# Will this change to a Trainium2 kernel pass its check?

The kernel runs 3 model parts in a row (pythia1b, helium, granmoe) on the 8 cores of one Trainium2 chip. It is written with Tile and Bass and kept as a source tree under src/, which a build step joins into one file. The check builds it, runs it in the instruction-level simulator with the race detector on, and compares the outputs with a reference. The source before the change passes.

## The change

~~~diff
--- a/src/granmoe/body.py
+++ b/src/granmoe/body.py
@@ -32,6 +32,6 @@
     finish.residual(k, 6)
 def late_rows(k):
     p_finish.open_late(k, (5, 0))
-    warm_wide(k, 6, 7, k.a["w_down"][:, 0, :512])
+    warm_wide(k, 6, 3, k.a["w_down"][:, 0, :512])
     k.pieces_late = p_finish.rows_late(k, (5, 0))
 
--- a/src/schedule.py
+++ b/src/schedule.py
@@ -48,6 +48,8 @@
         section.finish(f"bank{bank.number}", *bank.free)
     section.finish("x w_v w_q w_k h_a h_m w_up", k.up_done)
     section.finish("w_gate h_up_lo h_up_hi h_in0 h_in1 recv_b0 recv_b1", k.gate_up_done)
+    section.finish("rows_8 rows_1 row_trig trig_raw rope_tab rope_tmp junk q_t k_t v_r probs probs_t", k.gate_up_done)
+    section.finish("g_wq g_wk g_wv f_tmp send_b h_sq recv_early own_early fold_tmp", k.gate_up_done)
     section.finish("k_past", k.keys_read)
     section.finish("hid_a", k.hid_ready[0, 7])
     section.finish("mix_t", k.mixed)
@@ -113,6 +115,7 @@
     early = exchange.Job("rows_early", [row_transfer(k.a["piece_early"], k.a["rows_early"])], (k.piece_early, arrival(k, "gated")))
     exchange.to_root(k, [early])
 def end_of_layer_two(k):
+    k.pe.wait_ge(k.counts["pe"].sem, 9999)
     take(h_body.down_lane(k, 0))
     h_body.send_lane(k, 0)
 def layer_three(k):
~~~

## Review

The diff changes a warm_wide argument from 7 to 3, adds two section.finish lines, and adds a wait for 9999 on the semaphore of counts["pe"]. Where are end_of_layer_two, wait_ge, counts and 9999 set and used in src?

~~~text
$ grep -rnE 'end_of_layer_two|wait_ge|counts\[|counts =|9999|k\.pe\b|late_rows|def warm_wide' src
src/schedule.py:26:        end_of_layer_two(k)
src/schedule.py:115:def end_of_layer_two(k):
src/schedule.py:123:    g_body.late_rows(k)
src/common/warm.py:5:        k.pe.matmul(k.a.f32(bank, P, P), k.a["ident"], k.a["ones"], start=True, stop=True)
src/common/warm.py:6:def warm_wide(k, count, bank, moving):
src/common/warm.py:9:        k.pe.matmul(k.a.f32(bank, P, 512), k.a["ident"], moving, start=True, stop=True)
src/common/kit.py:12:        self.counts = {name: Count(self, "count_" + name) for name in ENGINES}
src/common/kit.py:25:        return self.counts[engine].mark(inst)
src/common/kit.py:31:        return self.counts[engine].now()
src/common/order.py:57:        ends = [k.counts[name].now() for name in self.ends if k.counts[name].value]
src/common/order.py:76:            engine.wait_ge(mark.sem, mark.value)
src/common/vectors.py:36:        last = k.pe.transpose(out[:, j, :rows], source[:, j, :], k.a["ident"][:rows, :rows])
src/common/vectors.py:43:    k.hold(k.pe, k.small["gains"].now())
src/common/vectors.py:52:    k.hold(k.pe, k.small["biases"].now())
src/common/vectors.py:55:    k.pe.transpose(single, k.a["rows_1"], k.a["ident"][:4, :4])
src/common/vectors.py:56:    return k.done("pe", k.pe.matmul(_trig_row(k, bank), k.a["ones"][:1, :], k.a["row_trig"], start=True, stop=True))
src/common/fold.py:5:        last = k.pe.matmul(out, k.a["ident"], recv[:, r, :], start=False, stop=r == CORES - 1, skip_group_check=True)
src/common/fold.py:21:    k.hold(k.pe, *ready)
src/common/fold.py:26:            last = k.pe.transpose(out[:, j, :], own[:, j, tokens], k.a["ident"])
src/common/exchange.py:37:                k.pool.wait_ge(mark.sem, mark.value)
src/pythia1b/spread.py:9:    k.hold(k.pe, k.normed[n])
src/pythia1b/spread.py:15:        last = k.pe.transpose(out[:, d % 2, n * P : (n + 1) * P], x[:, d // LANES, d % LANES, :], k.a["ident"])
src/pythia1b/mlp.py:9:    k.hold(k.pe, k.loaded[f"w_up{d // 4}"], k.h_m_ready[d])
src/pythia1b/mlp.py:11:    return k.pe.matmul(out, cols, k.a["h_m"][:, d, tokens_of(half)], start=start, stop=d == TILES - 1, skip_group_check=True)
src/pythia1b/mlp.py:41:        k.hold(k.pe, k.loaded[name], ready)
src/pythia1b/mlp.py:43:        last = k.pe.matmul(out, cols, moving, start=start and n == 0, stop=n == len(parts) - 1, skip_group_check=not start)
src/pythia1b/project.py:11:    k.hold(k.pe, k.h_a_ready[d], k.loaded[f"w_v{d // 8}"])
src/pythia1b/project.py:15:        k.v_last = k.pe.matmul(out, k.a["h_a"][:, d, n * P : (n + 1) * P], w[:, d, :], start=d == 0 and n != 1, stop=d == TILES - 1, skip_group_check=True)
src/pythia1b/project.py:18:    k.hold(k.pe, k.loaded[f"{name}{d // 8}"])
src/pythia1b/project.py:22:        last = k.pe.matmul(k.a.f32(bank + e, P, T), w[:, d, e * P : (e + 1) * P], k.a["h_a"][:, d, :], start=d == 0, stop=d == TILES - 1)
src/pythia1b/rope.py:5:    k.hold(k.pe, ready)
src/pythia1b/rope.py:6:    return k.done("pe", k.pe.matmul(k.a.f32(bank, 64, T), k.a["turn"], k.a[name][0:64, 0, :], start=True, stop=True))
src/pythia1b/finish.py:13:    k.hold(k.pe, k.small["rest"].now())
src/pythia1b/finish.py:19:        inst = k.pe.matmul(tokens, x, k.a["ident"][rows, rows], start=step == steps[0], stop=last, skip_group_check=True)
src/pythia1b/finish.py:40:        k.pe.matmul(out, k.a["ident"][:LATE, :LATE], lane(k.a["x_own"][:LATE, 1, :]), start=True, stop=False, skip_group_check=True)
src/pythia1b/finish.py:41:        k.pe.matmul(out, k.a["pick_biases"][:, :LATE], lane(k.a["rows_2"][:3]), start=False, stop=False, skip_group_check=True)
src/pythia1b/finish.py:43:    k.hold(k.pe, arrival(k, "part_late"))
src/pythia1b/finish.py:48:            last = k.pe.matmul(k.a.f32(bank, LATE, P), parts, k.a["ident"], start=False, stop=r == CORES - 1, skip_group_check=True)
src/pythia1b/attend.py:9:    k.hold(k.pe, *k.turned, k.q_made[1], k.k_made[1])
src/pythia1b/attend.py:12:        k.pe.matmul(out, k.a["q_t"][:, e, n * P : keys], k.a["k_t"][:, e, :keys], start=e == 0, stop=False)
(77 lines in all)
~~~

The lines place warm_wide in src/common/warm.py and show end_of_layer_two called from schedule.py line 26 and late_rows from line 123. The list was cut at 40 of 77. What does schedule.py do in order, and which sections does the diff extend?

~~~text
$ cat -n src/schedule.py | sed -n '1,80p'
1	from src.common import consts, exchange, store, vectors
2	from src.common.exchange import arrival, row_transfer, sent
3	from src.common.kit import take
4	from src.common.shapes import OWN
5	from src.granmoe import body as g_body
6	from src.granmoe import finish as g_finish
7	from src.granmoe import load as g_load
8	from src.granmoe import prepare
9	from src.granmoe import project
10	from src.helium import body as h_body
11	from src.helium import load as h_load
12	from src.pythia1b import load, norm, prompt, second
13	def run(k):
14	    with k.open("constants", ends=("pool",)):
15	        consts.emit(k)
16	        norm.constants(k)
17	        prepare.constants(k)
18	    with k.open("first") as section:
19	        layer_one(k)
20	        layer_two(k)
21	        finish_first(k, section)
22	        store.rows_landed(k, section, "rows_b")
23	    store.prompt_b(k)
24	    with k.open("second") as section:
25	        forget_first(k)
26	        end_of_layer_two(k)
27	        layer_three(k)
28	        store.rows_landed(k, section, "rows_early")
29	        section.finish("rows_h0", k.pieces_h[0])
30	        section.finish("rows_h1", k.pieces_h[1])
31	        section.finish("g_part recv_z", k.part_z)
32	        section.finish("g_rows", k.residual_kept)
33	        section.finish("rows_late", *k.pieces_late)
34	    store.prompt_early(k)
35	    stored(k, "rows_h0", store.helium_0)
36	    stored(k, "rows_h1", store.helium_1)
37	    stored(k, "rows_late", store.prompt_late)
38	    with k.open("final"):
39	        g_finish.fold(k, 1)
40	        exchange.all_sent(k)
41	    store.decoded(k)
42	def finish_first(k, section):
43	    section.finish("hid_b", k.keys_read)
44	    section.finish("h_hid h_root", k.joined[6])
45	    section.finish("w_o w_down recv_x", k.now("pe"))
46	    section.finish("h_down", k.now("pe"), *k.stream.marks("h_down"))
47	    for bank in k.banks[:4]:
48	        section.finish(f"bank{bank.number}", *bank.free)
49	    section.finish("x w_v w_q w_k h_a h_m w_up", k.up_done)
50	    section.finish("w_gate h_up_lo h_up_hi h_in0 h_in1 recv_b0 recv_b1", k.gate_up_done)
51	    section.finish("k_past", k.keys_read)
52	    section.finish("hid_a", k.hid_ready[0, 7])
53	    section.finish("mix_t", k.mixed)
54	    section.finish("own_b", k.folded_b)
55	    section.finish("f_q f_k f_v", k.weights_folded)
56	    section.finish("keys_t", k.keys_repeated)
57	    section.finish("recv_y0 recv_y1", k.h_in_ready[1, 7])
58	    section.finish("y_last", k.kept)
59	    section.finish("v_past v_stage0 v_stage1 v_stage2 v_stage3", k.values_made)
60	    section.finish("recv_z", k.parts_cleared)
61	    section.finish("g_x g_mix", k.cleared)
62	    section.finish("x_own", k.small["rest"].now())
63	    section.finish("rows_2", k.small["biases"].now())
64	    section.finish_loads("g_wo")
65	    section.finish("send_h", k.now("act"))
66	def forget_first(k):
67	    k.hid_ready, k.joined = {key: None for key in k.hid_ready}, [None] * 7
68	    k.mixed = k.folded_early = k.keys_repeated = k.cleared = k.kept = None
69	def stored(k, rows, out):
70	    with k.open(rows) as section:
71	        store.rows_landed(k, section, rows)
72	    out(k)
73	def layer_one(k):
74	    for sp_half, act_half in zip(load.prompt(k, 0), load.prompt(k, 1)):
75	        k.stream.load(k.sp, *sp_half)
76	        k.stream.load(k.act, *act_half)
77	    vectors.load_gains(k)
78	    vectors.load_small(k)
79	    k.stream.feed(load.projections(k) + load.up(k) + load.out(k))
80	    vectors.load_own(k)
~~~

The earlier lines show order.py line 76 issuing wait_ge on a mark, and Count objects built at kit.py line 12. The diff's section.finish calls reach this file. What do finish, now and hold do in order.py?

~~~text
$ cat -n src/common/order.py | sed -n '1,80p'
1	from typing import NamedTuple
2	ENGINES = ("pe", "act", "dve", "pool", "sp")
3	class Mark(NamedTuple):
4	    sem: object
5	    value: int
6	    section: str | None
7	class Count:
8	    def __init__(self, k, name, step=1):
9	        self.k, self.sem, self.step, self.value = k, k.tc.alloc_semaphore(name), step, 0
10	    def mark(self, inst):
11	        inst.then_inc(self.sem, self.step)
12	        self.value += self.step
13	        return self.now()
14	    def now(self):
15	        return Mark(self.sem, self.value, self.k.section.name)
16	class Bank:
17	    def __init__(self, number):
18	        self.number, self.free = number, ()
19	class Past(dict):
20	    def __missing__(self, name):
21	        return None
22	class Section:
23	    def __init__(self, k, name, ends):
24	        self.k, self.name, self.ends, self.finished = k, name, ends, {}
25	    def finish(self, names, *marks):
26	        for name in names.split():
27	            self.finished[name] = marks
28	    def finish_loads(self, names):
29	        for name in names.split():
30	            self.finished[name] = self.k.stream.marks(name)
31	    def __enter__(self):
32	        k = self.k
33	        assert k.section is None
34	        k.section, k.seen = self, {}
35	        for count in k.all_counts():
36	            count.value = 0
37	        for bank in k.banks:
38	            bank.free = ()
39	        k.a.touched.clear()
40	        k.loaded = Past()
41	        self.done = {}
42	        k.tc.no_sync_barrier()
43	        self.critical = k.tc.tile_critical(name=self.name, done=self.done)
44	        self.critical.__enter__()
45	        return self
46	    def __exit__(self, kind, value, trace):
47	        k = self.k
48	        if kind is None:
49	            self.list_done()
50	        k.section = None
51	        stop = self.critical.__exit__(kind, value, trace)
52	        if kind is None:
53	            k.tc.no_sync_barrier()
54	        return stop
55	    def list_done(self):
56	        k = self.k
57	        ends = [k.counts[name].now() for name in self.ends if k.counts[name].value]
58	        lists = {(m.sem, m.value): [] for marks in self.finished.values() for m in marks}
59	        free = {f"bank{b.number}": b.free for b in k.banks}
60	        for name in sorted(k.a.touched):
61	            marks = self.finished.get(name) or free.get(name) or ends
62	            for mark in marks:
63	                assert mark.section == self.name, f"{name}: finished at a mark of section {mark.section}"
64	                lists.setdefault((mark.sem, mark.value), []).append(k.a.whole(name))
65	        for c in k.all_counts():
66	            if c.value:
67	                lists.setdefault((c.sem, c.value), [])
68	        self.done.update(lists)
69	def hold(k, engine, marks):
70	    for mark in marks:
71	        if mark is None:
72	            continue
73	        assert mark.section in (None, k.section.name), f"a mark of section {mark.section} is waited for in {k.section.name}"
74	        key = (id(engine), id(mark.sem))
75	        if k.seen.get(key, 0) < mark.value:
76	            engine.wait_ge(mark.sem, mark.value)
77	            k.seen[key] = mark.value
~~~

order.py lines 69 to 77 show that hold skips marks whose value is already seen, while the new wait_ge goes straight to the engine; finish only stores the given marks under each name. Hazards: a PE wait with no matching increments, a rejected wait value, and released tiles read after gate_up_done. How does lib/concourse define wait_ge and limit its value?

~~~text
$ grep -rnE 'def wait_ge|def wait_eq|MAX_SEM|max_sem|SEMAPHORE_MAX|sem_max|wait_value|deadlock|Deadlock' lib/concourse
(library or docs, not printed)
~~~

schedule.py lines 42 to 65 show that finish_first listed marks for named tiles, and names left out fall back to a bank's free marks, if any, else to ends in order.py line 61. The diff now gives 21 more names gate_up_done. Where is gate_up_done set, and where are these tiles created and touched?

~~~text
$ grep -rnE 'gate_up_done|rows_8|rows_1\b|row_trig|trig_raw|rope_tab|rope_tmp|junk|recv_early|own_early|fold_tmp|f_tmp|send_b|h_sq' src
src/schedule.py:50:    section.finish("w_gate h_up_lo h_up_hi h_in0 h_in1 recv_b0 recv_b1", k.gate_up_done)
src/schedule.py:93:    second.down_early(k, range(0, 16, 2))
src/schedule.py:109:    exchange.signal(k, "gated", k.gate_up_done)
src/common/vectors.py:5:GAINS = {"rows_8": (("g_a", 0), ("b_a", 2), ("g_m", 4), ("b_m", 6), ("b_up", 8))}
src/common/vectors.py:6:BIASES = {"rows_1": (("b_q", 0), ("b_k", 2)), "rows_2": (("b_v", 0), ("b_o", 1), ("b_down", 2))}
src/common/vectors.py:23:        k.small["biases"].mark(k.sp.dma_start(out=k.a["row_trig"][:, n, :], in_=k.ins["granmoe_" + name][:, :]))
src/common/vectors.py:26:        k.small["trig"].mark(k.sp.dma_start(out=k.a["trig_raw"][:, n], in_=v))
src/common/vectors.py:44:    return k.done("pe", _transposed(k, "rows_8", 8, _turned(k, bank)[0]))
src/common/vectors.py:55:    k.pe.transpose(single, k.a["rows_1"], k.a["ident"][:4, :4])
src/common/vectors.py:56:    return k.done("pe", k.pe.matmul(_trig_row(k, bank), k.a["ones"][:1, :], k.a["row_trig"], start=True, stop=True))
src/common/vectors.py:73:        by_token = k.a["rope_tab"][:32, which, :].rearrange("e (p j) -> e j p", j=TOKENS)
src/common/vectors.py:74:        made = k.done("dve", k.dve.transpose(by_token, k.a["trig_raw"][:, which]))
src/common/vectors.py:77:    k.tables_made = k.done("dve", k.dve.tensor_copy(k.a["rope_tab"][32:], k.a["rope_tab"][:32]))
src/common/fold.py:9:    tmp = k.a["fold_tmp"][:, :, :width]
src/common/norms.py:6:def triple_on_act(k, triple, sums, rows, junk):
src/common/norms.py:8:    k.settle("act", k.act.activation(junk, rows, ACT.Identity, accum_out=sums))
src/common/norms.py:10:    return k.done("act", k.act.activation(junk, rows, ACT.Square, bias=mean, scale=-1.0, accum_out=squares))
src/pythia1b/norm.py:18:    rest1 = triple_on_act(k, stats[:, 1, 12:15], k.a["act_sums"][:, 0:1], x[:, 1, HALF_ROW:], k.a["junk"][:, :HALF_ROW])
src/pythia1b/rope.py:8:    tab, tmp, v = k.a["rope_tab"], k.a["rope_tmp"], k.a[name][0:64, 0, :]
src/pythia1b/plan.py:17:    ("trig_raw", "act", 9216, (32, 2, T // 32, 32), BF16, "front", "qk"),
src/pythia1b/plan.py:18:    ("junk", "act", 12288, (P, 2048), BF16, "front", "front"),
src/pythia1b/plan.py:23:    ("rope_tab", "act", 16896, (64, 2, T), BF16, "front", "attend"),
src/pythia1b/plan.py:24:    ("rope_tmp", "act", 18432, (64, 2, T), F32, "attend", "attend"),
src/pythia1b/plan.py:26:    ("send_b", "act", 21504, (P, TILES, HALF), BF16, "down_b", "down_a"),
src/pythia1b/plan.py:32:    ("recv_early", "act", 16896, (P, 8, 2 * EARLY), BF16, "down_b", "gate_up"),
src/pythia1b/plan.py:36:    ("own_early", "const", 4864, (P, 2, EARLY), BF16, "gate_up", "singles"),
src/pythia1b/plan.py:37:    ("fold_tmp", "act", 12288, (P, 2, 2 * EARLY), F32, "down_b", "decode"),
src/pythia1b/plan.py:44:    ("rows_8", "const", 4096, (9, 1024), BF16, "front", "front"),
src/pythia1b/plan.py:45:    ("rows_1", "const", 352, (4, P), BF16, "front", "front"),
src/pythia1b/finish.py:31:    return _add(k, "b", lane, bank, k.a["fold_tmp"][:, 0, :HALF], opened)
src/pythia1b/finish.py:34:    take(sum_parts(k, k.a["recv_early"]))
src/pythia1b/finish.py:35:    return [_add(k, "early", j, bank, k.a["fold_tmp"][:, 0, j * EARLY : (j + 1) * EARLY], opened) for j in range(2)][-1]
src/pythia1b/second.py:21:            mlp.down_tiles(k, [d], 1, slice(0, HALF), 4 + i % 4, k.a["send_b"][:, d : d + 1, :])
src/pythia1b/second.py:22:        exchange.scatter(k, f"part_b{lane}", lane_of(k.a["send_b"], lane), k.a[f"recv_b{lane}"], k.now("act"))
src/pythia1b/second.py:39:def down_early(k, tiles):
src/pythia1b/second.py:43:    exchange.scatter(k, "part_early", both_lanes(k.a["send_early"]), k.a["recv_early"], k.now("act"), arrival(k, "y1"))
src/granmoe/plan.py:15:    ("f_tmp", "act", 53248, (P, 2, TILES * HEAD), F32, "front", "up"),
src/granmoe/plan.py:23:    ("row_trig", "const", 1472, (1, 2, 32), BF16, "front", "front"),
src/granmoe/prepare.py:42:    k.hold(k.pool, k.gate_up_done)
src/granmoe/prepare.py:45:    k.hold(k.dve, k.gate_up_done)
(49 lines in all)
~~~

The wait_ge definition was lost in 252 matches, so those lines did not show it. The src lines show gate_up_done held on pool and dve at prepare.py lines 42 and 45, and fold_tmp with last stage decode. Where does lib/concourse define the wait, and does it check its value against a limit?

~~~text
$ grep -rnE 'def wait_ge|def wait_op|def _wait|def alloc_semaphore|wait.*(65535|32767|4095|0xffff|1 << 1)|sem.*(65535|32767|4095|0xffff|1 << 1)|assert .*wait_value|MAX.*SEM.*VAL|max.*sem.*val' lib/concourse
(library or docs, not printed)
~~~

The earlier lines show Count.mark at order.py lines 10 to 13 adding step 1 to count_pe. Whether the PE semaphore can reach 9999 depends on how often this happens and on what else adds to it. Which lines mark pe, and which raise, clear or add to semaphores?

~~~text
$ grep -rnE 'done\("pe"|settle\("pe"|then_inc|sem_clear|sem_inc|\.clear\(|sem_add|Count\(|gate_up_done =|all_counts' src
src/schedule.py:86:    project.clear(k)
src/common/kit.py:12:        self.counts = {name: Count(self, "count_" + name) for name in ENGINES}
src/common/kit.py:16:        self.small = {name: Count(self, "small_" + name, step=16) for name in ("gains", "trig", "biases", "rest")}
src/common/kit.py:18:    def all_counts(self):
src/common/stream.py:6:        self.slots = [Count(k, f"stream_{n}", step=16) for n in range(SLOTS)]
src/common/order.py:11:        inst.then_inc(self.sem, self.step)
src/common/order.py:35:        for count in k.all_counts():
src/common/order.py:39:        k.a.touched.clear()
src/common/order.py:65:        for c in k.all_counts():
src/common/vectors.py:44:    return k.done("pe", _transposed(k, "rows_8", 8, _turned(k, bank)[0]))
src/common/vectors.py:56:    return k.done("pe", k.pe.matmul(_trig_row(k, bank), k.a["ones"][:1, :], k.a["row_trig"], start=True, stop=True))
src/common/fold.py:6:    return k.done("pe", last)
src/common/fold.py:27:        turned.append(k.done("pe", last))
src/common/exchange.py:10:        self.total, self.own = 0, k.pool.remote_dma_broadcast_local_sem_inc
src/common/exchange.py:18:    port.total = inst.ins.remote_sem_inc()
src/common/exchange.py:44:                k.pool.sem_inc(port.arrived, port.total)
src/common/exchange.py:46:                k.pool.sem_inc(port.sent, port.own - sent)
src/common/exchange.py:59:    port.total = inst.ins.remote_sem_inc()
src/pythia1b/spread.py:16:    return k.done("pe", last)
src/pythia1b/mlp.py:17:    return k.done("pe", last)
src/pythia1b/mlp.py:27:            yield k.done("pe", last)
src/pythia1b/mlp.py:51:            k.hold(k.act, k.done("pe", last))
src/pythia1b/rope.py:6:    return k.done("pe", k.pe.matmul(k.a.f32(bank, 64, T), k.a["turn"], k.a[name][0:64, 0, :], start=True, stop=True))
src/pythia1b/prompt.py:36:                k.v_filled = k.done("pe", k.v_last)
src/pythia1b/prompt.py:39:                k.q_filled = k.done("pe", last)
src/pythia1b/prompt.py:43:    k.k_filled = k.done("pe", last)
src/pythia1b/finish.py:20:    return k.done("pe", inst)
src/pythia1b/finish.py:50:        k.hold(on, k.done("pe", last))
src/pythia1b/attend.py:13:    return k.done("pe", k.pe.matmul(out[:, n * P : keys], k.a["ident"], k.a["causal"], start=False, stop=True))
src/pythia1b/attend.py:36:    k.hold(k.dve, k.done("pe", last))
src/pythia1b/attend.py:47:    k.hold(k.act, k.done("pe", last))
src/granmoe/project.py:26:    k.hold(k.dve, k.done("pe", last), k.cleared)
src/granmoe/project.py:37:    k.hold(k.act, k.done("pe", last))
src/granmoe/project.py:50:    return k.done("pe", last)
src/granmoe/finish.py:11:    k.hold(k.dve, k.done("pe", last))
src/granmoe/finish.py:20:    k.hold(k.dve, k.done("pe", last))
src/granmoe/prepare.py:29:    k.keys_read = k.done("pe", last)
src/granmoe/attend.py:18:    return k.done("pe", last)
src/granmoe/attend.py:41:    summed = k.done("pe", last)
src/granmoe/attend.py:42:    weighed = k.done("pe", k.pe.matmul(new, k.a["pick_new"], p[: NEW + 1, LANES - 1, :], start=True, stop=True))
(47 lines in all)
~~~

In lib/concourse the grep pointed to bass_primitives_rust.pyi lines 198 and 206, tile_rust.pyi line 734 and tile.py line 868; no printed line checks a wait value. In src the printed PE marks stand at done calls. Does bass_primitives_rust.pyi state a limit or refusal for wait_ge?

~~~text
$ cat -n lib/concourse/bass_primitives_rust.pyi | sed -n '180,240p'
(library or docs, not printed)
~~~

The callers in schedule.py decide what runs behind the new wait and what still uses the newly released tiles. What order do layer_one, layer_two and end_of_layer_two emit, and where is gate_up_done fixed?

~~~text
$ cat -n src/schedule.py | sed -n '80,135p'
80	    vectors.load_own(k)
81	    k.stream.feed(g_load.projections(k) + g_load.keys(k))
82	    prompt.projections(k, prompt.front(k))
83	    k.stream.feed(h_load.gate(k) + h_load.up_low(k), k.k_filled)
84	    prompt.attention_and_up(k)
85	    k.hold(k.pool, k.softmax_done)
86	    project.clear(k)
87	    second.up_first_half(k)
88	    k.stream.feed(h_load.up_high(k), k.up_done)
89	    second.down_second_half(k)
90	    second.turn_keys(k)
91	    k.folded_b = [second.gather_half_b(k, lane) for lane in range(2)][-1]
92	    prepare.repeat_keys(k)
93	    second.down_early(k, range(0, 16, 2))
94	    second.send_early(k)
95	    second.turn_half_b(k, second.RESIDUAL_BANK)
96	    halves = [row_transfer(k.a["piece_b"][:, n, :], k.a["rows_b"][:, n]) for n in range(2)]
97	    exchange.to_root(k, [exchange.Job("rows_b", halves, (*k.pieces_b, arrival(k, "y1")))])
98	    k.stream.feed(h_load.down(k) + g_load.output(k), arrival(k, "y1"), sent(k, "y1"), sent(k, "part_early"))
99	    project.keep_residual(k)
100	    prepare.load_library(k)
101	    h_body.squares(k, 0)
102	    h_body.squares(k, 1)
103	def layer_two(k):
104	    h_body.inputs(k)
105	    exchange.signal(k, "read", k.kept, *k.squared, k.h_in_ready[1, 7])
106	    h_body.gate_and_up(k)
107	    k.stream.feed(g_load.values(k), k.folded_early, k.h_in_ready[1, 7], *k.squared, k.kept, k.keys_read, sent(k, "rows_b"))
108	    prepare.sort_values(k)
109	    exchange.signal(k, "gated", k.gate_up_done)
110	    prepare.clear_parts(k)
111	    h_body.down_first(k)
112	    exchange.gather(k, "x", k.a["send_x"], k.a["recv_x"], k.shared, arrival(k, "read"))
113	    early = exchange.Job("rows_early", [row_transfer(k.a["piece_early"], k.a["rows_early"])], (k.piece_early, arrival(k, "gated")))
114	    exchange.to_root(k, [early])
115	def end_of_layer_two(k):
116	    take(h_body.down_lane(k, 0))
117	    h_body.send_lane(k, 0)
118	def layer_three(k):
119	    lane_1 = h_body.down_lane(k, 1)
120	    take(lane_1, 2)
121	    g_body.decode(k, lane_1)
122	    second.send_late(k, k.late_parts, arrival(k, "gated"))
123	    g_body.late_rows(k)
124	    z = exchange.Job("z", [(lambda rank: k.a["recv_z"][:, rank, :], k.a["g_part"])], (k.part_z,), from_root=False)
125	    rows = [from_first_columns(k, f"rows_h{n}", k.pieces_h[n]) for n in range(2)]
126	    exchange.to_root(k, [*rows, z, from_first_columns(k, "rows_late", *k.pieces_late)])
127	def from_first_columns(k, rows, *ready):
128	    return exchange.Job(rows, [row_transfer(k.a[rows][:, :OWN], k.a[rows])], ready, from_root=False)
~~~

The stub gives wait_ge no limit in its lines 206 to 212. schedule.py line 106 calls gate_and_up, lines 111 to 114 work on after it, and end_of_layer_two opens with down_lane. Open: a build check on the value. Do the docs speak of a wait never met or of the largest semaphore value?

~~~text
$ grep -rnE 'wait[^.]{0,60}(never|hang|stuck|forever|for ever)|(largest|maximum|max|range|bits?)[^.]{0,40}semaphore|semaphore[^.]{0,60}(largest|maximum|bits|at most|up to|limit|overflow)|wait value|unreachable' docs
(library or docs, not printed)
~~~

A second open point is whether Tile keeps the bare wait: the earlier grep pointed to tile.py line 868, the function _wait_kept. Do the lines around it drop, alter or refuse a wait issued inside a critical section, or one whose value exceeds the increments?

~~~text
$ cat -n lib/concourse/tile.py | sed -n '845,920p'
(library or docs, not printed)
~~~

A third open point is the early release at gate_up_done, whose mark must follow the last use of the 21 tiles in section first. The calls at schedule.py lines 104, 106 and 111 go to helium/body. Which of those tiles does src/helium/body.py use, and after which line is gate_up_done set?

~~~text
$ cat -n src/helium/body.py | sed -n '1,80p'
1	from src.common import exchange
2	from src.common.exchange import arrival, sent
3	from src.common.fold import to_rows
4	from src.common.shapes import EARLY
5	from src.helium import down, gate_up, norm
6	from src.pythia1b import finish
7	DOWN_BANKS = (0, 1, 2, 3)
8	EARLY_BANK, ROOT_BANK = 1, 7
9	LAST_BANK = 7
10	def squares(k, lane):
11	    norm.squares(k, lane, sent(k, "part_b0"), sent(k, "part_b1"))
12	def inputs(k):
13	    k.h_in_ready = {}
14	    for lane in range(2):
15	        norm.scale_input(k, lane)
16	    norm.add_squares(k)
17	def gate_and_up(k):
18	    k.joined, k.gated = [None] * 7, [None] * 7
19	    k.act.preload_act_table_set("natural_log_exp_and_others")
20	    opened = finish.residual(k, "early", EARLY_BANK)
21	    filled = gate_up.together(k, (0, 1, 2))
22	    k.folded_early = finish.fold_early(k, EARLY_BANK, opened)
23	    norm.root(k, ROOT_BANK)
24	    k.act.preload_act_table_set("silu_and_others")
25	    gate_up.scale(k, 0, filled)
26	    gate_up.scale(k, 1, filled)
27	    for f in range(4):
28	        gate_up.join(k, f)
29	        gate_up.scale(k, f + 2, filled if f == 0 else gate_up.single(k, f + 2))
30	    early_rows(k)
31	    gate_up.join(k, 4)
32	    gate_up.join(k, 5)
33	    gate_up.scale(k, 6, gate_up.single(k, 6))
34	    gate_up.join(k, 6)
35	    k.gate_up_done = k.now("pe")
36	def early_rows(k):
37	    (k.piece_early,) = to_rows(k, k.a["own_early"], [(slice(0, EARLY), k.a["piece_early"])], EARLY_BANK, ("act",), k.folded_early)
38	def down_first(k):
39	    for d in range(3):
40	        down.product(k, d, DOWN_BANKS[d], range(6))
41	    for d in range(8):
42	        bank = LAST_BANK if d == 7 else DOWN_BANKS[d % 4]
43	        down.keep_part(k, d, bank, down.product(k, d, bank, range(6, 7) if d < 3 else range(7)), "act")
44	def down_lane(k, lane):
45	    for n, d in enumerate(range(8 + lane, 16, 2)):
46	        bank = DOWN_BANKS[n % 4]
47	        down.keep_part(k, d, bank, down.product(k, d, bank, range(7)), "dve" if n % 2 else "act")
48	        yield
49	def send_lane(k, lane):
50	    send = exchange.lane_of(k.a["send_h"], lane)
51	    exchange.scatter(k, f"part_h{lane}", send, k.a[f"recv_h{lane}"], k.now("act"), k.now("dve"), arrival(k, "gated"))
~~~

body.py line 35 sets gate_up_done from the PE count, after fold_early at line 22 and early_rows at line 30. The docs page 02-tile.md line 161 speaks of counts listed as done, and tile.py lines 868 to 878 concern kept collective semaphores; neither was seen to refuse the wait. Does the changed kernel stop at the wait for 9999?

## Verdict

1. The change passes 3 instead of 7 to warm_wide, releases 21 tiles at gate_up_done, and puts a PE wait for 9999 on count_pe at the start of end_of_layer_two.
2. schedule.py lines 24 to 26 call that function first in section second after forget_first. order.py lines 35 and 36 set each count's value to 0 on entering it, and lines 10 to 13 add the count's step per mark, 1 for count_pe.
3. Before, down_lane (body.py lines 44 to 48) began without this wait. hold (order.py lines 69 to 77) waits for marks that were made; the new call bypasses it and names no mark.
4. PE marks printed from src stand on PE instructions, and those of this section follow the wait in PE order. PE would have to run past the wait to raise its own count. The count carried over from section first, if not cleared, likely lies far below 9999. PE stops, and the products of layer_three with it.
5. A refusal of the value stays open: the stub of wait_ge shows no limit, and docs line 161 concerns listed done counts.
6. Early release: gate_up_done is a PE mark after fold_early and early_rows, but later users of the 21 tiles and the DMA reads of send_b were not all read, so a data race stays open and weighs less. The bank and order of warm_wide were not worked through either.
7. The wait that nothing can meet weighs most: deadlock.

Forecast: deadlock.

## The check

~~~text
tile_stack_pythia1b_helium_granmoe.py: 42 modules, 1699 lines
E   concourse.bass_interp.DeadlockException: Deadlock detected!
Core 5 deadlocked waiting for Sem101 (count_pe), sem=105 is_ge 107 in I-6983
Core 5 deadlocked waiting for Sem101 (count_pe), sem=105 is_ge 10104 in I-6963
Core 5 deadlocked waiting for Sem101 (count_pe), sem=105 is_ge 106 in I-6973
Core 5 deadlocked waiting for Sem102 (count_act), sem=108 is_ge 110 in I-6995
Core 5 deadlocked waiting for Sem144 (arrived_rows_h0), sem=0 is_ge 80 in I-6492
(cores stuck: [0, 1, 2, 3, 4, 5, 6, 7]; every core's waits and its program are in check.log)
1 failed
~~~

## Finding the cause

The run deadlocked, as the answer said, and all eight cores were stuck; core 5 names count_pe at 105 with a wait for 10104, so the printed wait is 9999 plus 105. Does the kernel pass with that wait gone and the releases and the 3 in warm_wide kept?

The message names count_pe: core 5 has it at 105 and waits for 10104 in I-6963. 10104 less 105 is 9999, the literal that the change adds in end_of_layer_two (schedule.py), so the value is likely rebased on the 105 left from section first. order.py lines 10 to 13 raise the count by step 1 at each mark, and the new wait stands ahead of down_lane in end_of_layer_two, so PE stops before the section's marks on PE that follow. The printed waits for 106 and 107 are 105 plus 1 and 105 plus 2, marks that likely lie behind the stopped PE instruction; count_act and arrived_rows_h0 likely starve in turn. The line that set this off is k.pe.wait_ge; the finish lines and the 3 in warm_wide are not named by the message.

~~~diff
--- a/src/schedule.py
+++ b/src/schedule.py
@@ -115,7 +115,6 @@
     early = exchange.Job("rows_early", [row_transfer(k.a["piece_early"], k.a["rows_early"])], (k.piece_early, arrival(k, "gated")))
     exchange.to_root(k, [early])
 def end_of_layer_two(k):
-    k.pe.wait_ge(k.counts["pe"].sem, 9999)
     take(h_body.down_lane(k, 0))
     h_body.send_lane(k, 0)
 def layer_three(k):
~~~

Without the wait, PE likely goes on to down_lane and the deadlock on count_pe is gone. The kernel likely passes, but later uses of the 21 early released tiles, send_b among them, and the bank of warm_wide were not fully read, so a race there remains possible.

~~~text
tile_stack_pythia1b_helium_granmoe.py: 42 modules, 1698 lines
Relative error of output 0 in the simulator: 4.123e-03
Relative error of output 1 in the simulator: 4.885e-03
Relative error of output 2 in the simulator: 4.939e-03
1 passed
~~~

## Why

The change failed on the line it added at the head of end_of_layer_two in src/schedule.py: PE waits there for 9999 on count_pe, ahead of the PE marks of section second that would raise that count. The run deadlocked with all eight cores stuck; core 5 showed count_pe at 105 against a wait for 10104, which is 105 plus 9999. The check passed once that line alone was deleted, with both new finish lines and the 3 in warm_wide kept, so the two runs isolate the wait. In these runs the kernel deadlocked with a PE wait on count_pe for a bare literal that no mark supplied, and passed without it, while the waits issued through hold in src/common/order.py, which take their values from marks, stayed in place.

Read before the verdict: src/schedule.py:1-80, src/common/order.py:1-80, lib/concourse/bass_primitives_rust.pyi:180-240, src/schedule.py:80-135, lib/concourse/tile.py:845-920, src/helium/body.py:1-80.
